# Will this change to a Trainium2 kernel pass its check?

The kernel runs 3 model parts in a row (tinystar, lstm, stablelm) on the 8 cores of one Trainium2 chip. It is written with Tile and Bass and kept as a source tree under src/, which a build step joins into one file. The check builds it, runs it in the instruction-level simulator with the race detector on, and compares the outputs with a reference. The source before the change passes.

## The change

~~~diff
--- a/src/duet.py
+++ b/src/duet.py
@@ -46,11 +46,10 @@
         project.first_rows(s, self.arena, self.c, self.ls, 6)
     def statistics(self, s):
         heads.statistics(s, self.sl)
+    def own_columns(self, s):
         load.own_input(s, self.c, self.sl, self.own)
     def turned(self, s):
         heads.turned(s, self.arena, self.c, self.sl)
-    def scaled(self, s):
-        heads.scaled(s, s.act, self.arena, self.sl, 1)
     def qkv(self, part):
         return lambda s: heads.project(s, self.arena, self.c, self.sl, part)
     def rotate(self, s):
@@ -70,13 +69,13 @@
     def pieces(self):
         low, high = (0, 1), (2, 3)
         return (
-            (self.second_drive, self.by_step(2), self.by_step(3), self.own_inputs(0), self.turn(2), self.late(3), self.drive(1, low), self.warm(2),
-             self.turn(2)),
+            (self.second_drive, self.by_step(2), self.by_step(3), self.own_inputs(0), self.turn(2), self.late(3), self.drive(1, low), self.turn(2)),
             (self.drive(1, high), self.by_step(4), self.by_step(5), self.own_inputs(1), self.columns, self.late(3), self.drive(2, low)),
-            (self.product(0), self.first_rows, self.turn(3), self.late(3), self.turned_rows(0), self.drive(2, high), self.turn(1), self.warm(2)),
-            (self.statistics, self.by_step(6), self.by_step(7), self.late(3), self.own_inputs(2), self.drive(3, low)),
-            (self.drive(3, high), self.scaled, self.turn(4), self.late(3), self.own_inputs(3), self.qkv(0)),
-            (self.turn(4), self.late(4), self.qkv(1), self.rotate, self.qkv(2)),
+            (self.product(0), self.drive(2, (2,)), self.first_rows, self.turn(3), self.late(3), self.drive(2, (3,)), self.turned_rows(0),
+             self.turn(3)),
+            (self.statistics, self.by_step(6), self.by_step(7), self.late(3), self.own_inputs(2), self.drive(3, (0, 1, 2))),
+            (self.drive(3, (3,)), self.turn(4), self.late(3), self.own_inputs(3), self.own_columns, self.qkv(0), self.turn(2)),
+            (self.turn(4), self.late(4), self.qkv(1), self.rotate),
             (self.product(1), self.queries, self.decode.prepare, self.late(4), self.turn(4), self.scores(0), self.turned_rows(1),
              self.scores(1), self.rows(0)),
             (self.late(5), self.product(2), self.rows(1), self.exp, self.turn(4), self.scores(2), self.weigh(0), self.weigh(1),
@@ -107,7 +106,6 @@
                 norm.power(lanes, c, sl, self.exchange.cc.last_trigger)
                 with Section(lanes, "centre") as s:
                     self.turned(s)
-                    self.turn(4)(s)
         self.mix()
         for half in range(2):
             self.exchange.gather(sl.mixall[half][:].rearrange("p r u b -> p r (u b)"), sl.mixt[half][:].rearrange("p u b -> p (u b)"))
@@ -134,10 +132,11 @@
             d.mix(s, 1)
             d.take(s, 0)
             d.take(s, 1)
+            self.qkv(2)(s)
+            self.turned_rows(3)(s)
             d.finish(s, 0)
-            self.turned_rows(3)(s)
+            d.spread(s, 3)
             d.mix(s, 2)
-            d.spread(s, 3)
             d.mix(s, 3)
             d.new_weights(s, 1)
             d.take(s, 2)
--- a/src/stablelm/heads.py
+++ b/src/stablelm/heads.py
@@ -12,9 +12,9 @@
     s.done(s.dve, p.mv, p.rstd, p.xn, p.x)
     for h in range(2):
         n = norm.turn(s, c, 6 + h, arena.bank16(6 + h), [p.xn[:, k * P:(k + 1) * P] for k in range(4 * h, 4 * h + 4)], ready[h])
-        if h == 0:
-            s.dve.wait(s.pe, n)
-            scaled(s, s.dve, arena, p, 0)
+        lane = (s.dve, s.act)[h]
+        lane.wait(s.pe, n)
+        scaled(s, lane, arena, p, h)
     s.done(s.pe, p.xn, c.ident, arena.pairs[3])
 def scaled(s, lane, arena, p, h):
     ps = arena.bank16(6 + h)
@@ -22,17 +22,13 @@
         i = k % 4
         norm.scale(s, lane, p.ht[:, k, :], ps[:, i * P:(i + 1) * P], p.vec[:, k:k + 1], p.vec[:, KT + k:KT + k + 1])
     s.give(6 + h, lane)
-    s.give("ht", lane)
     s.done(lane, p.ht, p.vec, arena.pairs[3])
 def project(s, arena, c, p, n):
     nc = s.lanes.nc
     bank, cols = 6 + n % 2, slice(n * OWN, (n + 1) * OWN)
     s.claim(s.pe, bank)
     ps = arena.bank(bank)[:, 0:OWN]
-    order = (*range(4), *range(8, 12), *range(4, 8), *range(12, 16))
-    for k in order:
-        if k == 4:
-            s.claim(s.pe, "ht")
+    for k in range(KT):
         nc.tensor.matmul(ps, lhsT=p.ht[:, k, :], rhs=p.w[n][:, k, :], start=k == 0, stop=False)
     k = s.pe.mark(nc.tensor.matmul(ps, lhsT=c.ones[:, 0:P], rhs=p.bias[:, cols], start=False, stop=True))
     s.give(p.w[n].name, s.pe, k)
--- a/src/stablelm/plan.py
+++ b/src/stablelm/plan.py
@@ -44,7 +44,7 @@
         self.conv = dead.take("sl_conv", [P, 2, P], F32)
         assert dead.at <= arena.region("const", skip=11 * KB).at
         self.ht = arena.region("act", skip=26112).take("sl_ht", [P, KT, P], BF16)
-        late = arena.region("act", skip=26112)
+        late = arena.region("act", skip=16 * KB)
         self.m1 = late.take("sl_m1", [P, HEADS, P], BF16)
         self.mix32 = late.take("sl_mix32", [P, OWN], F32)
         self.mixb = late.take("sl_mixb", [P, OWN], BF16)
~~~

## Review

The change moves steps between sections of src/duet.py, drops the give and claim of "ht", and moves the late region in src/stablelm/plan.py from skip 26112 to 16 KB. Which files does src/ hold?

~~~text
$ wc -l src/*
    1 src/NAME
  206 src/build.py
   38 src/common/arena.py
   35 src/common/consts.py
   30 src/common/exchange.py
   15 src/common/moves.py
   29 src/common/norm.py
   73 src/common/order.py
   42 src/common/stream.py
    6 src/common/types.py
    7 src/common/warm.py
  145 src/duet.py
   63 src/lstm/cell.py
    6 src/lstm/config.py
   18 src/lstm/load.py
   31 src/lstm/plan.py
   35 src/lstm/project.py
   33 src/lstm/start.py
   27 src/lstm/steps.py
    9 src/main.py
   25 src/outputs.py
   47 src/schedule.py
  142 src/stablelm/attend.py
   11 src/stablelm/config.py
   89 src/stablelm/heads.py
   17 src/stablelm/keys.py
   42 src/stablelm/load.py
   16 src/stablelm/output.py
   54 src/stablelm/plan.py
  168 src/tinystar/attend.py
   14 src/tinystar/config.py
   79 src/tinystar/ffn.py
   17 src/tinystar/layers.py
   54 src/tinystar/load.py
   41 src/tinystar/plan.py
   66 src/tinystar/project.py
   61 src/tinystar/start.py
 1792 total
~~~

The listing shows 37 files, with src/duet.py at 145 lines and src/stablelm/plan.py at 54. What order of sections and steps does src/duet.py set before the change?

~~~text
$ cat -n src/duet.py | sed -n '1,80p'
1	from src.common import norm
2	from src.common.order import Section
3	from src.common.types import Act
4	from src.common.warm import warm
5	from src.lstm import cell, project, start, steps
6	from src.lstm.config import EARLY
7	from src.stablelm import attend, heads, load, output
8	class Duet:
9	    def __init__(self, lanes, arena, c, ls, sl, keys, stream, exchange, ins, vectors):
10	        self.lanes, self.arena, self.c, self.ls, self.sl, self.stream, self.exchange = lanes, arena, c, ls, sl, stream, exchange
11	        self.keys, self.decode = keys, attend.Decode(lanes.nc, arena, c, sl)
12	        self.own, self.vectors, self.ins = lanes.dma(), vectors, ins
13	    def turn(self, n):
14	        return lambda s: self.keys.turn(s, n)
15	    def pump(self, n):
16	        return lambda s: self.stream.pump(s, n)
17	    def late(self, n):
18	        def piece(s):
19	            s.sp.wait(s.dve, s.dve.n)
20	            self.stream.pump(s, n)
21	        return piece
22	    def drive(self, i, quarters, step=(0, 1)):
23	        return lambda s: cell.drive(s, self.arena, self.c, self.ls, i, quarters, step)
24	    def second_drive(self, s):
25	        s.pe.wait(s.dve, s.dve.n)
26	        self.drive(0, range(4), (1,))(s)
27	    def columns(self, s):
28	        load.columns(s, self.arena, self.c, self.sl, 4)
29	    def warm(self, n):
30	        def piece(s):
31	            warm(s, self.arena, 5, self.c.ident[:], self.ls.w_back[:, 0, :], n)
32	            s.done(s.pe, self.c.ident)
33	        return piece
34	    def by_step(self, n):
35	        return lambda s: s.give(("inputs", n // 2), s.dve, cell.by_step(s, s.dve, self.ls, n // 2, n % 2))
36	    def own_inputs(self, i):
37	        def piece(s):
38	            s.sp.wait(s.dve, s.dve.n)
39	            project.own_columns(s, self.c, self.ls, i, self.own)
40	        return piece
41	    def product(self, i):
42	        return lambda s: project.product(s, self.arena, self.c, self.ls, i, 7)
43	    def turned_rows(self, i):
44	        return lambda s: project.turned(s, self.arena, self.c, self.ls, i, 7)
45	    def first_rows(self, s):
46	        project.first_rows(s, self.arena, self.c, self.ls, 6)
47	    def statistics(self, s):
48	        heads.statistics(s, self.sl)
49	        load.own_input(s, self.c, self.sl, self.own)
50	    def turned(self, s):
51	        heads.turned(s, self.arena, self.c, self.sl)
52	    def scaled(self, s):
53	        heads.scaled(s, s.act, self.arena, self.sl, 1)
54	    def qkv(self, part):
55	        return lambda s: heads.project(s, self.arena, self.c, self.sl, part)
56	    def rotate(self, s):
57	        heads.rotate(s, self.sl)
58	    def queries(self, s):
59	        heads.spread(s, self.arena, self.c, self.sl, self.decode)
60	    def scores(self, g):
61	        return lambda s: self.decode.scores(s, g)
62	    def rows(self, *groups):
63	        return lambda s: self.decode.rows(s, *groups)
64	    def exp(self, s):
65	        self.c.table(s, Act.Exp)
66	    def weigh(self, g):
67	        return lambda s: self.decode.weigh(s, g)
68	    def spread(self, g):
69	        return lambda s: self.decode.spread(s, g)
70	    def pieces(self):
71	        low, high = (0, 1), (2, 3)
72	        return (
73	            (self.second_drive, self.by_step(2), self.by_step(3), self.own_inputs(0), self.turn(2), self.late(3), self.drive(1, low), self.warm(2),
74	             self.turn(2)),
75	            (self.drive(1, high), self.by_step(4), self.by_step(5), self.own_inputs(1), self.columns, self.late(3), self.drive(2, low)),
76	            (self.product(0), self.first_rows, self.turn(3), self.late(3), self.turned_rows(0), self.drive(2, high), self.turn(1), self.warm(2)),
77	            (self.statistics, self.by_step(6), self.by_step(7), self.late(3), self.own_inputs(2), self.drive(3, low)),
78	            (self.drive(3, high), self.scaled, self.turn(4), self.late(3), self.own_inputs(3), self.qkv(0)),
79	            (self.turn(4), self.late(4), self.qkv(1), self.rotate, self.qkv(2)),
80	            (self.product(1), self.queries, self.decode.prepare, self.late(4), self.turn(4), self.scores(0), self.turned_rows(1),
~~~

Lines 70 to 79 show the old pieces up to qkv(2), where scaled follows drive(3, high); statistics, at lines 47 to 49, also calls load.own_input. How are the pieces run with the LSTM steps, and what does the tail with d.mix and turned_rows(3) look like?

~~~text
$ cat -n src/duet.py | sed -n '80,145p'
80	            (self.product(1), self.queries, self.decode.prepare, self.late(4), self.turn(4), self.scores(0), self.turned_rows(1),
81	             self.scores(1), self.rows(0)),
82	            (self.late(5), self.product(2), self.rows(1), self.exp, self.turn(4), self.scores(2), self.weigh(0), self.weigh(1),
83	             self.turned_rows(2), self.scores(3), self.rows(2, 3), self.spread(0), self.spread(1)),
84	        )
85	    def sends(self):
86	        ls, sl, gather = self.ls, self.sl, self.exchange.gather
87	        inputs = lambda n: lambda: start.send_inputs(ls, self.exchange, n)
88	        rows = lambda i: lambda: self.outputs.rows(self.exchange, ls, i)
89	        tokens = lambda: self.outputs.tokens(self.exchange, ls)
90	        return ((inputs(4), inputs(5)), (inputs(6),), (lambda: gather(sl.x[:], ls.first[:]), inputs(7)), (), (rows(0),), (), (rows(1),),
91	                (rows(2), tokens))
92	    def run(self, outputs):
93	        self.outputs = outputs
94	        lanes, arena, c, ls, sl = self.lanes, self.arena, self.c, self.ls, self.sl
95	        for n in range(EARLY):
96	            start.send_inputs(ls, self.exchange, n, hold=n == 1)
97	        with Section(lanes, "start_state") as s:
98	            start.start_state(s, arena, c, ls)
99	            c.table(s, Act.Sigmoid)
100	            load.small(s, self.ins, sl, self.vectors)
101	            s.sp.wait(s.act, s.act.n)
102	            self.stream.pump(s, 2)
103	            self.keys.turn(s, 4)
104	        for n, (pieces, sends) in enumerate(zip(self.pieces(), self.sends())):
105	            steps.run(lanes, arena, c, ls, n, self.exchange, pieces, sends)
106	            if n == 3:
107	                norm.power(lanes, c, sl, self.exchange.cc.last_trigger)
108	                with Section(lanes, "centre") as s:
109	                    self.turned(s)
110	                    self.turn(4)(s)
111	        self.mix()
112	        for half in range(2):
113	            self.exchange.gather(sl.mixall[half][:].rearrange("p r u b -> p r (u b)"), sl.mixt[half][:].rearrange("p u b -> p (u b)"))
114	        outputs.rows(self.exchange, ls, 3)
115	        outputs.store_tokens()
116	        for i in range(4):
117	            outputs.store_rows(i)
118	        for half in range(2):
119	            output.run(lanes, arena, sl, half)
120	            rows = slice(half * 64, half * 64 + 64)
121	            self.exchange.to_first(sl.y2all[half][rows], sl.y2[rows], lambda r: sl.y2all[half][rows, r, :])
122	        for half in range(2):
123	            outputs.store_last(sl.y2all[half], half)
124	    def mix(self):
125	        d = self.decode
126	        with Section(self.lanes, "mix") as s:
127	            self.stream.pump(s, len(self.stream.loads) - self.stream.sent)
128	            d.weigh(s, 2)
129	            d.weigh(s, 3)
130	            self.product(3)(s)
131	            d.mix(s, 0)
132	            d.new_weights(s, 0)
133	            d.spread(s, 2)
134	            d.mix(s, 1)
135	            d.take(s, 0)
136	            d.take(s, 1)
137	            d.finish(s, 0)
138	            self.turned_rows(3)(s)
139	            d.mix(s, 2)
140	            d.spread(s, 3)
141	            d.mix(s, 3)
142	            d.new_weights(s, 1)
143	            d.take(s, 2)
144	            d.take(s, 3)
145	            d.finish(s, 1)
~~~

Which tiles do heads.statistics, turned, scaled, project and rotate in src/stablelm/heads.py read and write, and with what waits?

~~~text
$ cat -n src/stablelm/heads.py | sed -n '1,80p'
1	from src.common import moves, norm
2	from src.common.types import P, Alu, Axis
3	from src.stablelm.config import BATCH, E, EPS, GROUPS, HEADS, KT, OWN, PER, ROT
4	def halves(p):
5	    x = p.x[:].rearrange("b r n -> b (r n)")
6	    return [x[:, h * 512:(h + 1) * 512] for h in range(2)]
7	def statistics(s, p):
8	    norm.stats(s, halves(p), p, EPS)
9	    s.done(s.dve, p.x)
10	def turned(s, arena, c, p):
11	    ready = [norm.centre(s, p.xn[:, h * 512:(h + 1) * 512], x, p) for h, x in enumerate(halves(p))]
12	    s.done(s.dve, p.mv, p.rstd, p.xn, p.x)
13	    for h in range(2):
14	        n = norm.turn(s, c, 6 + h, arena.bank16(6 + h), [p.xn[:, k * P:(k + 1) * P] for k in range(4 * h, 4 * h + 4)], ready[h])
15	        if h == 0:
16	            s.dve.wait(s.pe, n)
17	            scaled(s, s.dve, arena, p, 0)
18	    s.done(s.pe, p.xn, c.ident, arena.pairs[3])
19	def scaled(s, lane, arena, p, h):
20	    ps = arena.bank16(6 + h)
21	    for k in (*range(4 * h, 4 * h + 4), *range(8 + 4 * h, 12 + 4 * h)):
22	        i = k % 4
23	        norm.scale(s, lane, p.ht[:, k, :], ps[:, i * P:(i + 1) * P], p.vec[:, k:k + 1], p.vec[:, KT + k:KT + k + 1])
24	    s.give(6 + h, lane)
25	    s.give("ht", lane)
26	    s.done(lane, p.ht, p.vec, arena.pairs[3])
27	def project(s, arena, c, p, n):
28	    nc = s.lanes.nc
29	    bank, cols = 6 + n % 2, slice(n * OWN, (n + 1) * OWN)
30	    s.claim(s.pe, bank)
31	    ps = arena.bank(bank)[:, 0:OWN]
32	    order = (*range(4), *range(8, 12), *range(4, 8), *range(12, 16))
33	    for k in order:
34	        if k == 4:
35	            s.claim(s.pe, "ht")
36	        nc.tensor.matmul(ps, lhsT=p.ht[:, k, :], rhs=p.w[n][:, k, :], start=k == 0, stop=False)
37	    k = s.pe.mark(nc.tensor.matmul(ps, lhsT=c.ones[:, 0:P], rhs=p.bias[:, cols], start=False, stop=True))
38	    s.give(p.w[n].name, s.pe, k)
39	    lane = s.dve if n % 2 else s.act
40	    s.give(bank, lane, moves.copy_after(s, lane, p.qkv[:, cols], ps, (s.pe, k)))
41	    s.hand(s.pe, p.ht)
42	    s.done(s.pe, p.w[n], p.bias, c.ones, arena.pairs[3])
43	    s.done(lane, p.qkv, arena.pairs[3])
44	def rotate(s, p):
45	    nc = s.lanes.nc
46	    x = p.qkv[:, 0:2 * OWN].rearrange("p (h t r) -> p h t r", h=2 * HEADS, r=ROT)[:, :, 0:2, :]
47	    a, b = (p.rot[:, i, :].rearrange("p (h t r) -> p h t r", t=2, r=ROT) for i in range(2))
48	    s.dve.wait_self()
49	    s.dve.mark(nc.vector.tensor_tensor(a, x, p.cs[:, 0:2, :].unsqueeze(1).to_broadcast([P, 2 * HEADS, 2, ROT]), Alu.mult))
50	    for t in range(2):
51	        one = p.cs[:, 2 + t:3 + t, :].to_broadcast([P, 2 * HEADS, ROT])
52	        s.dve.mark(nc.vector.tensor_tensor(b[:, :, t, :], x[:, :, 1 - t, :], one, Alu.mult))
53	    s.dve.wait_self()
54	    n = s.dve.mark(nc.vector.tensor_tensor(x, a, b, Alu.add))
55	    s.dve.wait_self()
56	    q, k = p.qkv[:, 0:OWN], p.qkv[:, OWN:2 * OWN]
57	    s.dve.mark(nc.vector.tensor_tensor(k, q, k, Alu.mult))
58	    s.dve.wait_self()
59	    s.dve.mark(nc.vector.tensor_reduce(p.stat[:, 7, :], k.rearrange("p (h e) -> p h e", e=E), axis=Axis.X, op=Alu.add))
60	    moves.copy_after(s, s.act, p.qd[:], q, (s.dve, n))
61	    s.done(s.dve, p.qkv, p.rot, p.cs, p.stat)
62	    s.done(s.act, p.qkv, p.qd)
63	def regroup(s, p, ps, values, out, picks, rows=slice(0, P)):
64	    nc, n = s.lanes.nc, rows.stop - rows.start
65	    spread = p.conv[:, picks, 0:n].rearrange("p (c j) -> p c j", j=PER)
66	    cols = n // PER
67	    first = rows.start // PER
68	    wide = values[:, first:first + cols].unsqueeze(2).to_broadcast([P, cols, PER])
69	    k = s.dve.mark(nc.vector.tensor_tensor(spread, wide, p.place[:].unsqueeze(1).to_broadcast([P, cols, PER]), Alu.mult))
70	    s.pe.wait(s.dve, k)
71	    k = s.pe.mark(nc.tensor.matmul(ps[rows, 0:GROUPS], lhsT=p.conv[:, picks, 0:n], rhs=p.quarter[:], start=True, stop=True))
72	    k = moves.copy_after(s, s.dve, out[rows], ps[rows, 0:GROUPS], (s.pe, k))
73	    s.done(s.pe, p.conv, p.quarter)
74	    s.done(s.dve, p.conv, p.place, p.stat)
75	    return k
76	def spread(s, arena, c, p, decode):
77	    cleared = s.dve.mark(s.lanes.nc.vector.memset(p.qx[:], 0.0))
78	    ps = arena.bank16(6)[:, 0:2 * P]
79	    s.claim(s.pe, 6)
80	    n = moves.turn(s, c, ps, [p.qd[:, t::2] for t in range(2)])
~~~

Lines 27 to 43 of src/stablelm/heads.py read p.ht and p.w[n] on PE and give p.w[n].name afterwards, and duet.py lines 124 to 145 show mix pumping the remaining loads first. How do give, claim, hand, done and Section work in src/common/order.py?

~~~text
$ cat -n src/common/order.py | sed -n '1,73p'
1	class Lane:
2	    def __init__(self, engine, sem):
3	        self.engine, self.sem, self.n, self.seen = engine, sem, 0, {}
4	    def mark(self, inst, by=1):
5	        inst.then_inc(self.sem, by)
6	        self.n += by
7	        return self.n
8	    def wait(self, other, n):
9	        if n > self.seen.get(other, 0):
10	            self.engine.wait_ge(other.sem, n)
11	            self.seen[other] = n
12	    def wait_self(self):
13	        self.wait(self, self.n)
14	class Lanes:
15	    def __init__(self, tc, dmas):
16	        nc = tc.nc
17	        self.tc, self.nc = tc, nc
18	        self.spare = [tc.alloc_semaphore(f"dma{i}") for i in range(dmas)]
19	        self.pe = Lane(nc.tensor, tc.alloc_semaphore("lane_pe"))
20	        self.act = Lane(nc.scalar, tc.alloc_semaphore("lane_act"))
21	        self.dve = Lane(nc.vector, tc.alloc_semaphore("lane_dve"))
22	        self.pool = Lane(nc.gpsimd, tc.alloc_semaphore("lane_pool"))
23	        self.sp = Lane(nc.sync, None)
24	        self.dmas = []
25	    def dma(self):
26	        lane = Lane(None, self.spare.pop(0))
27	        self.dmas.append(lane)
28	        return lane
29	class Section:
30	    def __init__(self, lanes, name):
31	        self.lanes, self.name, self.keys, self.credits, self.arrivals = lanes, name, {}, {}, {}
32	        self.ends, self.hands, self.banks = {}, [], {}
33	        self.pe, self.act, self.dve, self.pool, self.sp = lanes.pe, lanes.act, lanes.dve, lanes.pool, lanes.sp
34	    def _all(self):
35	        return [self.pe, self.act, self.dve, self.pool, self.sp, *self.lanes.dmas]
36	    def __enter__(self):
37	        for lane in self._all():
38	            lane.n, lane.seen = 0, {}
39	        self.guard = self.lanes.tc.tile_critical(name=self.name, done=self.keys)
40	        self.guard.__enter__()
41	        return self
42	    def done(self, lane, *tensors):
43	        self.banks.update({(lane, t.name): (lane.n, t) for t in tensors if t.name.startswith("banks")})
44	        self.ends.setdefault(lane, {}).update((t.name, t) for t in tensors if not t.name.startswith("banks"))
45	    def hand(self, lane, *tensors, skip=0):
46	        self.hands.append((lane, lane.n + skip, tensors))
47	    def early(self, lane, *tensors):
48	        lane.engine.clobber_nop([lane.engine.lower_ap(t[:]) for t in tensors])
49	    def give(self, what, lane, n=None):
50	        self.credits.setdefault(what, []).append((lane, lane.n if n is None else n))
51	    def claim(self, lane, *what):
52	        for one in what:
53	            for other, n in self.credits.pop(one, ()):
54	                lane.wait(other, n)
55	    def arrived(self, lane, tensor):
56	        for dma, n in self.arrivals.get(tensor.name, ()):
57	            lane.wait(dma, n)
58	    def load(self, lane, out, in_, *tensors, engine=None, run=None):
59	        cap = {"max_dma_last_dim": run} if run else {}
60	        n = lane.mark((engine or self.lanes.nc.sync).dma_start(out=out, in_=in_, **cap), 16)
61	        if tensors:
62	            self.done(lane, *tensors)
63	        return n
64	    def __exit__(self, *args):
65	        if args[0] is None:
66	            for (lane, _), (n, bank) in self.banks.items():
67	                self.keys.setdefault((lane.sem, n), []).append(bank[:])
68	            for lane, n, tensors in self.hands:
69	                self.keys.setdefault((lane.sem, min(n, lane.n)), []).extend(t[:] for t in tensors)
70	            for lane in self._all():
71	                if lane.n:
72	                    self.keys.setdefault((lane.sem, lane.n), []).extend(t[:] for t in self.ends.get(lane, {}).values())
73	        return self.guard.__exit__(*args)
~~~

Which SBUF region and offset does each tile of src/stablelm/plan.py hold, the late region included?

~~~text
$ cat -n src/stablelm/plan.py | sed -n '1,54p'
1	from src.common.types import BF16, F32, P
2	from src.stablelm.config import BATCH, CHUNK, GROUPS, HALF, HEADS, KT, OWN, PER, ROT, RUN
3	KB = 1024
4	VALUES = (("ring", 18 * KB), ("ring", 27 * KB), ("ring", 36 * KB), ("ring", 45 * KB), ("raw", 0), ("ring", 0), ("keys", 0), ("keys", 8 * KB))
5	class Plan:
6	    def __init__(self, arena):
7	        const = arena.region("const", skip=14 * KB + 512)
8	        self.rows = const.take("sl_rows", [2 * KT, P], BF16)
9	        self.vec = const.take("sl_vec", [P, 2 * KT], F32)
10	        self.bias = const.take("sl_bias", [1, 3 * OWN], BF16)
11	        self.cs16 = const.take("sl_cs16", [P, 4, ROT], BF16)
12	        self.cs = const.take("sl_cs", [P, 4, ROT], F32)
13	        self.stack = const.take("sl_stack", [P, OWN // HEADS], BF16)
14	        self.place = const.take("sl_place", [P, PER], F32)
15	        self.quarter = const.take("sl_quarter", [P, GROUPS], F32)
16	        self.w = [arena.region("ring", skip=skip * KB).take(f"sl_w{n}", [P, KT, OWN], BF16) for n, skip in (("q", 0), ("k", 9), ("v", 54))]
17	        self.w_o = arena.region("ring", skip=9 * KB).take("sl_w_o", [P, KT, OWN], BF16)
18	        keys = arena.region("keys")
19	        self.keys = [keys.take(f"sl_k{i}", [P, CHUNK, P, 2], BF16) for i in range(BATCH // CHUNK)]
20	        keys = arena.region("keys", skip=P)
21	        self.raw = [keys.take(f"sl_raw{i}", [P, CHUNK, RUN], BF16) for i in range(BATCH // CHUNK)]
22	        places = [(name, skip + at) for name, skip in VALUES for at in (0, 4 * KB)]
23	        self.values = [arena.region(name, skip=skip).take(f"sl_v{i}", [P, CHUNK, RUN], BF16) for i, (name, skip) in enumerate(places)]
24	        early = arena.region("act")
25	        self.x = early.take("sl_x", [P, 8, P], BF16)
26	        self.xown = early.take("sl_xown", [P, OWN], BF16)
27	        self.st = early.take("sl_st", [P, 2, 6], F32)
28	        self.mv = early.take("sl_mv", [P, 2], F32)
29	        self.rstd = early.take("sl_rstd", [P, 1], F32)
30	        self.stat = early.take("sl_stat", [P, 8, GROUPS], F32)
31	        early = arena.region("act", skip=3 * KB)
32	        self.qkv = early.take("sl_qkv", [P, 3 * OWN], F32)
33	        self.rot = early.take("sl_rot", [P, 2, 8 * 2 * ROT], F32)
34	        self.qd = early.take("sl_qd", [P, OWN], BF16)
35	        self.qx = early.take("sl_qx", [P, 2, HEADS, BATCH], BF16)
36	        late = arena.region("act", skip=8 * KB)
37	        self.y2all = [late.take(f"sl_y2all{i}", [P, 8, OWN], BF16) for i in range(2)]
38	        self.xn = arena.region("act", skip=43904).take("sl_xn", [P, HALF], BF16)
39	        dead = arena.region("const", skip=2 * KB)
40	        self.scores = dead.take("sl_scores", [P, GROUPS, P], F32)
41	        self.back = dead.take("sl_back", [P, GROUPS, P], BF16)
42	        self.weights = dead.take("sl_weights", [P, GROUPS, P], BF16)
43	        self.px = [dead.take(f"sl_px{g}", [P, 2, 8, PER], BF16) for g in range(GROUPS)]
44	        self.conv = dead.take("sl_conv", [P, 2, P], F32)
45	        assert dead.at <= arena.region("const", skip=11 * KB).at
46	        self.ht = arena.region("act", skip=26112).take("sl_ht", [P, KT, P], BF16)
47	        late = arena.region("act", skip=26112)
48	        self.m1 = late.take("sl_m1", [P, HEADS, P], BF16)
49	        self.mix32 = late.take("sl_mix32", [P, OWN], F32)
50	        self.mixb = late.take("sl_mixb", [P, OWN], BF16)
51	        self.mixt = [late.take(f"sl_mixt{i}", [P, 2, P // 2], BF16) for i in range(2)]
52	        self.y2 = late.take("sl_y2", [P, OWN], BF16)
53	        late = arena.region("act", skip=30 * KB)
54	        self.mixall = [late.take(f"sl_mixall{i}", [P, 8, 2, P // 2], BF16) for i in range(2)]
~~~

plan.py lines 46 to 52 put sl_ht and the old late tiles at the same act offset 26112, and the change moves m1, mix32, mixb, mixt and y2 to 16 KB. Which act tiles does src/lstm/plan.py hold there?

~~~text
$ cat -n src/lstm/plan.py | sed -n '1,31p'
1	from src.common.types import BF16, F32, P
2	from src.lstm.config import FT, HID, KT, PER, SEQS, STEPS
3	class Plan:
4	    def __init__(self, arena):
5	        early = arena.region("act", skip=3072)
6	        self.xt = [early.take(f"ls_xt{n}", [P, 8, FT * PER], BF16) for n in range(STEPS)]
7	        act = arena.region("act", skip=12 * 1024)
8	        self.state = [act.take(f"ls_state{i}", [P, 2, KT, SEQS], BF16) for i in range(4)]
9	        self.h0t = act.take("ls_h0t", [P, KT, SEQS], BF16)
10	        self.xs = [act.take(f"ls_xs{i}", [P, 2, FT, SEQS], BF16) for i in range(4)]
11	        self.xown = act.take("ls_xown", [P, STEPS, SEQS], BF16)
12	        self.send = [act.take(f"ls_send{i}", [P, SEQS], BF16) for i in range(2)]
13	        self.cell = [act.take(f"ls_cell{i}", [P, SEQS], F32) for i in range(2)]
14	        self.gate = act.take("ls_gate", [P, 4, SEQS], F32)
15	        self.prod = act.take("ls_prod", [P, 2, SEQS], F32)
16	        self.xsend = act.take("ls_xsend", [P, STEPS, FT, PER], BF16)
17	        self.yt = act.take("ls_yt", [P, 2, SEQS], BF16)
18	        self.y1 = [act.take(f"ls_y1{i}", [SEQS, 2, P], BF16) for i in range(4)]
19	        self.y0 = arena.region("act", skip=46080).take("y0", [P, FT * P], BF16)
20	        const = arena.region("const", skip=11 * 1024)
21	        self.w_own = const.take("ls_w_own", [P, KT, P], BF16)
22	        self.b_in = const.take("ls_b_in", [1, 4 * P], BF16)
23	        self.b_own = const.take("ls_b_own", [P, 1], F32)
24	        raw = arena.region("raw")
25	        self.w_in = raw.take("ls_w_in", [P, KT, 4 * P], BF16)
26	        self.w_back = raw.take("ls_w_back", [P, KT, 4 * P], BF16)
27	        self.h0 = [arena.region("ring", skip=(8 + 9 * i) * 1024).take(f"ls_h0{i}", [SEQS, HID // 2], BF16) for i in range(2)]
28	        late = arena.region("ring", skip=62 * 1024)
29	        self.c0 = late.take("ls_c0", [SEQS, P], BF16)
30	        self.b_row = late.take("ls_b_row", [1, P], BF16)
31	        self.first = late.take("ls_first", [P, P], BF16)
~~~

Act 16384-19968 lies within state[1] and state[2]. How do product, turned, first_rows and own_columns in src/lstm/project.py use banks 6 and 7 and their waits?

~~~text
$ cat -n src/lstm/project.py | sed -n '1,35p'
1	import concourse.bass as bass
2	from src.common import moves
3	from src.common.types import P, Alu
4	from src.lstm.config import FT, KT, SEQS
5	def own_columns(s, c, p, i, lane):
6	    src = p.xs[i][:, :, bass.ds(c.pid % FT, 1), :].rearrange("p t f b -> p t (f b)")
7	    s.load(lane, p.xown[:, 2 * i:2 * i + 2, :], src, p.xown, p.xs[i])
8	def product(s, arena, c, p, i, bank):
9	    nc = s.lanes.nc
10	    ps = arena.bank(bank)[:, 0:2 * SEQS]
11	    s.claim(s.pe, bank)
12	    for k in range(KT):
13	        last = nc.tensor.matmul(ps, lhsT=p.w_own[:, k, :], rhs=p.state[i][:, :, k, :], start=k == 0, stop=k == KT - 1)
14	    s.dve.wait(s.pe, s.pe.mark(last))
15	    n = s.dve.mark(nc.vector.scalar_tensor_tensor(p.yt[:].rearrange("p t b -> p (t b)"), ps, p.b_own[:, 0:1],
16	                                                  p.xown[:, 2 * i:2 * i + 2, :].rearrange("p t b -> p (t b)"), Alu.add, Alu.add))
17	    s.give(bank, s.dve)
18	    s.give("yt", s.dve, n)
19	    s.done(s.pe, p.w_own, p.state[i], arena.pairs[bank // 2])
20	    s.done(s.dve, p.yt, p.b_own, p.xown, arena.pairs[bank // 2])
21	def turned(s, arena, c, p, i, bank):
22	    ps = arena.bank16(bank)[0:SEQS, 0:2 * P]
23	    s.claim(s.pe, bank, "yt")
24	    n = moves.turn(s, c, ps, [p.yt[:, t, :] for t in range(2)])
25	    s.give(bank, s.act, moves.copy_after(s, s.act, p.y1[i][:].rearrange("p t u -> p (t u)"), ps, (s.pe, n)))
26	    s.done(s.pe, p.yt, c.ident, arena.pairs[bank // 2])
27	    s.hand(s.act, p.y1[i])
28	    s.done(s.act, arena.pairs[bank // 2])
29	def first_rows(s, arena, c, p, bank):
30	    ps = arena.bank16(bank)[:, 0:P]
31	    s.claim(s.pe, bank, "yt")
32	    n = moves.turn(s, c, ps, [p.yt[:].rearrange("p t b -> p (t b)")[:, 0:P]])
33	    s.give(bank, s.dve, moves.copy_after(s, s.dve, p.first[:], ps, (s.pe, n)))
34	    s.done(s.pe, p.yt)
35	    s.hand(s.dve, p.first)
~~~

How do take, mix and finish in the second half of src/stablelm/attend.py claim banks and write m1, mix32, mixb and mixt?

~~~text
$ cat -n src/stablelm/attend.py | sed -n '81,142p'
81	        for h in range(HEADS):
82	            rows = slice(h * PER, (h + 1) * PER)
83	            moves.copy(s, s.dve if h < 2 else s.act, out[rows, h], src[rows])
84	        for lane in (s.act, s.dve):
85	            self.note(s, lane, "spread", g)
86	            s.done(lane, p.stat, p.weights, p.back, p.px[g])
87	    def mix(self, s, g):
88	        nc, p, bank = self.nc, self.p, MIX[g]
89	        s.claim(s.pe, bank)
90	        self.follow(s, s.pe, "spread", g)
91	        ps = self.arena.bank(bank)[:, 0:8 * PER]
92	        for b in range(g * PER, (g + 1) * PER):
93	            values, at = p.values[b // CHUNK], b % PER * 8
94	            s.arrived(s.pe, values)
95	            for pair in range(2):
96	                last = nc.tensor.matmul(ps[:, at:at + 8], lhsT=values[:, b % CHUNK, pair * P:(pair + 1) * P], rhs=p.px[g][:, pair, :, b % PER],
97	                                        start=at == 0 and pair == 0, stop=b % PER == PER - 1 and pair == 1, skip_group_check=True)
98	        s.pe.mark(last)
99	        self.note(s, s.pe, "mixed", g)
100	        s.done(s.pe, p.px[g], self.arena.pairs[bank // 2], *p.values[PARTS * g:PARTS * (g + 1)])
101	    def take(self, s, g):
102	        p, pair = self.p, self.arena.pairs[MIX[g] // 2]
103	        src = self.arena.bank(MIX[g])[:, 0:8 * PER].rearrange("p (b h s) -> p s h b", h=HEADS, s=2)
104	        for t, lane in enumerate((s.act, s.dve)):
105	            rows = slice(t * E, (t + 1) * E)
106	            self.follow(s, lane, "mixed", g)
107	            moves.copy(s, lane, p.m1[rows, :, g * PER:(g + 1) * PER], src[rows, t])
108	            self.note(s, lane, "taken", g)
109	            s.give(MIX[g], lane)
110	            s.done(lane, p.m1, pair)
111	    def new_weights(self, s, half):
112	        rows = slice(half * 64, half * 64 + 64)
113	        for g in (2 * half, 2 * half + 1):
114	            self.follow(s, s.dve, "spread", g)
115	        s.dve.wait_self()
116	        s.claim(s.pe, 6)
117	        s.give(6, s.dve, regroup(s, self.p, self.arena.bank(6), self.p.stat[:, 5, :], self.p.stat[:, 6, :], half, rows))
118	    def finish(self, s, half):
119	        nc, p = self.nc, self.p
120	        rows = slice(half * 64, half * 64 + 64)
121	        for g in (2 * half, 2 * half + 1):
122	            self.follow(s, s.pe, "taken", g)
123	        s.claim(s.pe, half)
124	        ps = self.arena.bank(half)[rows, 0:OWN]
125	        for h in range(HEADS):
126	            last = nc.tensor.matmul(ps[:, h * E:(h + 1) * E], lhsT=p.m1[:, h, rows], rhs=p.stack[:], start=h == 0, stop=h == 3, skip_group_check=True)
127	        n = s.pe.mark(last)
128	        heads = lambda t: t.rearrange("p (h e) -> p h e", e=E)
129	        new = heads(p.qkv[rows, 2 * OWN:])
130	        s.dve.wait_self()
131	        s.dve.mark(nc.vector.tensor_tensor(heads(p.mix32[rows, :]), new, p.stat[rows, 6, :].unsqueeze(2).to_broadcast([64, HEADS, E]), Alu.mult))
132	        s.dve.wait_self()
133	        s.dve.wait(s.pe, n)
134	        n = s.dve.mark(nc.vector.tensor_tensor(p.mixb[rows, :], p.mix32[rows, :], ps, Alu.add))
135	        s.claim(s.pe, 7)
136	        s.pe.wait(s.dve, n)
137	        out = self.arena.bank16(7)[:, 0:P]
138	        n = moves.turn(s, self.c, out, [p.mixb[rows, u * P:(u + 1) * P] for u in range(2)], rows)
139	        s.give(7, s.dve, moves.copy_after(s, s.dve, p.mixt[half][:].rearrange("p u b -> p (u b)"), out, (s.pe, n)))
140	        s.done(s.pe, p.m1, p.stack, p.mixb, self.c.ident, self.arena.pairs[0], self.arena.pairs[3])
141	        s.hand(s.dve, p.mixt[half])
142	        s.done(s.dve, p.mix32, p.mixb, p.stat, p.qkv, self.arena.pairs[0], self.arena.pairs[3])
~~~

attend.py 128-131 read sl_qkv on DVE after a DVE self wait, while heads.py 39-40 copy part 2 on ACT. Which lines in lib/concourse mention race, uninit, unwritten, stale or shadow?

~~~text
$ grep -rnE '(?i)race|uninit|unwritten|stale|shadow' lib/concourse
(library or docs, not printed)
~~~

Which engine and count does copy_after in src/common/moves.py mark, and does it add a wait on any other lane?

~~~text
$ cat -n src/common/moves.py | sed -n '1,15p'
1	from src.common.types import P
2	def turn(s, c, out, tiles, rows=slice(0, P)):
3	    n, at = rows.stop - rows.start, 0
4	    for t in tiles:
5	        cols = t.shape[-1]
6	        last = s.lanes.nc.tensor.transpose(out[0:cols, at:at + n], t, c.ident[rows, rows])
7	        at += n
8	    return s.pe.mark(last)
9	def copy(s, lane, out, in_):
10	    nc = s.lanes.nc
11	    return lane.mark((nc.scalar.copy if lane is s.act else nc.vector.tensor_copy)(out, in_))
12	def copy_after(s, lane, out, in_, *counts):
13	    for other, n in counts:
14	        lane.wait(other, n)
15	    return copy(s, lane, out, in_)
~~~

For the call at heads.py 40 with part 2, moves.py 12-15 make ACT wait for the PE count and mark ACT, with no wait on another lane. Does lib/concourse/bass_interp_rust.pyi near the check_uninitialized_reads property tell if bytes written through an older overlapping tile count as written?

~~~text
$ cat -n lib/concourse/bass_interp_rust.pyi | sed -n '425,490p'
(library or docs, not printed)
~~~

bass_interp_rust.pyi 461-463 say that, with check_uninitialized_reads at its default, a read raises where its bytes were never written or their latest writer was a different tensor; the flag is off where a run does not test data values. Does the changed mix section fail at the sl_qkv read?

## Verdict

1. The change moves qkv(2) from step5 into mix, just before turned_rows(3) and finish(0). ACT copies part 2 into sl_qkv columns 512-767 (heads.py 39-40).
2. A section boundary ordered this before. Now finish (attend.py 130-131) reads those columns on DVE after a DVE self wait; the PE wait at 133 comes later. No DVE wait for the ACT copy stands between.
3. PE must first run 17 matmuls and ACT the copy, while DVE has finished take(1) and likely reads first. Those bytes, act 5120-6144, lie in ls_xt1 and ls_xt2 (lstm/plan.py 5-6); parts 0 and 1 and rotate write columns 0-511. By default the simulator rejects another tensor's bytes.
4. Late tiles: act 16384-19968 lies within state[1] and state[2], last read by product(1) and product(2) in step6 and step7. sl_ht at 26112-30208 is disjoint. Boundary waits inside the library were not opened; likely safe.
5. The removed "ht" claim is replaced by the centre boundary. Bank 6 is claimed after new_weights gives it, so no cycle shows.

Forecast: bad read.

## The check

~~~text
tile_stack_tinystar_lstm_stablelm.py: 35 modules, 1617 lines
E   concourse.bass_interp.WorkerFailure: Worker process crashed during simulation: 2 (exit code 1), 4 (exit code 1), 5 (exit code 1), 6 (exit code 1), 8 (exit code 1)
E   Worker 2 raised RuntimeError: Attempt to read data for sbuf tensor timed_kernel/sl_qkv_246 (id: 159) accessed memory that's potentially conflicting with
E     - timed_kernel/ls_xt1_140 (debug: Some(OpDebugInfo(OpDebugInfoData { op_name: None, tensorizer_id: None, filename: Some("tile_stack_tinystar_lstm_stablelm.py"), lineno: Some(40), bass_funcname: Some("common_arena__Arena.place"), kernel_name: Some("test_tile_stack_tinystar_lstm_stablelm:timed_kernel"), 
E     - timed_kernel/ls_xt2_141 (debug: Some(OpDebugInfo(OpDebugInfoData { op_name: None, tensorizer_id: None, filename: Some("tile_stack_tinystar_lstm_stablelm.py"), lineno: Some(40), bass_funcname: Some("common_arena__Arena.place"), kernel_name: Some("test_tile_stack_tinystar_lstm_stablelm:timed_kernel"), 
E    [len(self.mem_ids) = 190]
E   caused by RuntimeError: in instruction I-4205: OpDebugInfo(OpDebugInfoData { op_name: None, tensorizer_id: None, filename: Some("tile_stack_tinystar_lstm_stablelm.py"), lineno: Some(685), bass_funcname: Some("stablelm_attend__Decode.finish"), kernel_name: Some("test_tile_stack_tinystar_lstm_stablelm:timed_kernel"), 
E   (The other workers' errors are in this exception's `raised`, and on stderr.)
1 failed
~~~

## Finding the cause

The run answered with a rejected read of sl_qkv in finish, over ls_xt1 and ls_xt2 bytes, in worker 2. Do the other workers' errors in check.log name the same tensor, or any further failure?

~~~text
$ grep -rnE 'Attempt to read|caused by|Race|deadlock|conflicting' check.log
34:RuntimeError: Attempt to read data for sbuf tensor timed_kernel/sl_qkv_246 (id: 159) accessed memory that's potentially conflicting with
55:RuntimeError: Attempt to read data for sbuf tensor timed_kernel/sl_qkv_246 (id: 159) accessed memory that's potentially conflicting with
76:RuntimeError: Attempt to read data for sbuf tensor timed_kernel/sl_qkv_246 (id: 159) accessed memory that's potentially conflicting with
97:RuntimeError: Attempt to read data for sbuf tensor timed_kernel/sl_qkv_246 (id: 159) accessed memory that's potentially conflicting with
118:RuntimeError: Attempt to read data for sbuf tensor timed_kernel/sl_qkv_246 (id: 159) accessed memory that's potentially conflicting with
136:E   Worker 2 raised RuntimeError: Attempt to read data for sbuf tensor timed_kernel/sl_qkv_246 (id: 159) accessed memory that's potentially conflicting with
140:E   caused by RuntimeError: in instruction I-4205: OpDebugInfo(OpDebugInfoData { op_name: None, tensorizer_id: None, filename: Some("tile_stack_tinystar_lstm_stablelm.py"), lineno: Some(685), bass_funcname: Some("stablelm_attend__Decode.finish"), kernel_name: Some("test_tile_stack
~~~

Lines 34, 55, 76, 97 and 118 of check.log name the same tensor, sl_qkv; the 'caused by' line printed, 140, names Decode.finish, and no Race or deadlock line is printed. Which waits of DVE on ACT exist in src/, so that one behind qkv(2) and before finish(0) could be found if it were there?

~~~text
$ grep -rnE 'dve\.wait\(s\.act|follow\(s, s\.dve|self\.qkv\(2\)|wait\(other' src
src/duet.py:135:            self.qkv(2)(s)
src/common/moves.py:14:        lane.wait(other, n)
src/common/order.py:54:                lane.wait(other, n)
src/lstm/cell.py:47:    s.dve.wait(s.act, sig)
src/lstm/cell.py:49:    s.dve.wait(s.act, tan)
src/lstm/cell.py:59:    s.dve.wait(s.act, n)
src/stablelm/attend.py:14:            lane.wait(other, n)
src/stablelm/attend.py:53:        self.follow(s, s.dve, "rows", g)
src/stablelm/attend.py:67:        self.follow(s, s.dve, "weighed", g)
src/stablelm/attend.py:114:            self.follow(s, s.dve, "spread", g)
~~~

The listing shows s.dve.wait(s.act, ...) at lines 47, 49 and 59 of src/lstm/cell.py, none in src/duet.py or src/stablelm, and follow calls on DVE at attend.py 53, 67 and 114. How does the changed mix in src/duet.py now order qkv(2), turned_rows(3), finish(0) and the spreads?

~~~text
$ cat -n src/duet.py | sed -n '100,144p'
100	            s.sp.wait(s.act, s.act.n)
101	            self.stream.pump(s, 2)
102	            self.keys.turn(s, 4)
103	        for n, (pieces, sends) in enumerate(zip(self.pieces(), self.sends())):
104	            steps.run(lanes, arena, c, ls, n, self.exchange, pieces, sends)
105	            if n == 3:
106	                norm.power(lanes, c, sl, self.exchange.cc.last_trigger)
107	                with Section(lanes, "centre") as s:
108	                    self.turned(s)
109	        self.mix()
110	        for half in range(2):
111	            self.exchange.gather(sl.mixall[half][:].rearrange("p r u b -> p r (u b)"), sl.mixt[half][:].rearrange("p u b -> p (u b)"))
112	        outputs.rows(self.exchange, ls, 3)
113	        outputs.store_tokens()
114	        for i in range(4):
115	            outputs.store_rows(i)
116	        for half in range(2):
117	            output.run(lanes, arena, sl, half)
118	            rows = slice(half * 64, half * 64 + 64)
119	            self.exchange.to_first(sl.y2all[half][rows], sl.y2[rows], lambda r: sl.y2all[half][rows, r, :])
120	        for half in range(2):
121	            outputs.store_last(sl.y2all[half], half)
122	    def mix(self):
123	        d = self.decode
124	        with Section(self.lanes, "mix") as s:
125	            self.stream.pump(s, len(self.stream.loads) - self.stream.sent)
126	            d.weigh(s, 2)
127	            d.weigh(s, 3)
128	            self.product(3)(s)
129	            d.mix(s, 0)
130	            d.new_weights(s, 0)
131	            d.spread(s, 2)
132	            d.mix(s, 1)
133	            d.take(s, 0)
134	            d.take(s, 1)
135	            self.qkv(2)(s)
136	            self.turned_rows(3)(s)
137	            d.finish(s, 0)
138	            d.spread(s, 3)
139	            d.mix(s, 2)
140	            d.mix(s, 3)
141	            d.new_weights(s, 1)
142	            d.take(s, 2)
143	            d.take(s, 3)
144	            d.finish(s, 1)
~~~

Lines 34 to 118 of check.log show five sl_qkv errors, and src/duet.py 135-137 show no DVE wait for ACT between qkv(2) and finish(0). Does a DVE wait for the ACT copy, placed right after qkv(2), let the check pass?

The message names a read of sl_qkv in Decode.finish that met bytes last written through ls_xt1 and ls_xt2. Line 131 of src/stablelm/attend.py reads columns 512 to 767 of sl_qkv on DVE. Lines 39 and 40 of src/stablelm/heads.py, as listed before the change, fill those columns on ACT when n is 2, after a PE count, and mark only ACT. The change put self.qkv(2)(s) at src/duet.py line 135, in the section mix that also runs finish(0) at line 137. Before, step5 held it, and the section boundary ordered the copy ahead of the read. In finish, DVE waits for itself at attend.py line 130, before the read, and for PE at line 133, after it. DVE therefore read before the ACT copy of part 2 was done.

~~~diff
--- a/src/duet.py
+++ b/src/duet.py
@@ -133,6 +133,7 @@
             d.take(s, 0)
             d.take(s, 1)
             self.qkv(2)(s)
+            s.dve.wait(s.act, s.act.n)
             self.turned_rows(3)(s)
             d.finish(s, 0)
             d.spread(s, 3)
~~~

The check likely passes. The wait names the ACT count right after the copy of part 2, so DVE reads sl_qkv in finish(0) only after it. That copy waits for PE, whose matmuls need no DVE work issued after the wait, so no cycle is expected.

~~~text
tile_stack_tinystar_lstm_stablelm.py: 35 modules, 1618 lines
Relative error of output 0 in the simulator: 4.513e-03
Relative error of output 1 in the simulator: 4.838e-03
Relative error of output 2 in the simulator: 5.945e-03
1 passed
~~~

## Why

The change moves qkv(2) from the pieces, where it followed rotate, into the section mix, ahead of finish(0). In src/stablelm/heads.py, project copies part 2 into the sl_qkv columns from 2 * OWN on, on ACT, and marks ACT. In src/stablelm/attend.py, finish reads those columns on DVE after a wait for DVE itself; its PE wait follows the read. The changed kernel stopped in Decode.finish, at a read of sl_qkv whose bytes conflicted with ls_xt1 and ls_xt2. Adding s.dve.wait(s.act, s.act.n) directly after qkv(2) in src/duet.py, with the rest of the change kept, made the check pass, so the runs isolate this missing order. Across these versions, the check passed where a section boundary or a DVE wait for ACT's count stood between ACT's copy and finish's read, and failed where neither did.

Read before the verdict: src/duet.py:1-80, src/duet.py:80-145, src/stablelm/heads.py:1-80, src/common/order.py:1-73, src/stablelm/plan.py:1-54, src/lstm/plan.py:1-31, src/lstm/project.py:1-35, src/stablelm/attend.py:81-142, src/common/moves.py:1-15, lib/concourse/bass_interp_rust.pyi:425-490.
